# Will this change to a Trainium2 kernel pass its check?

The kernel runs 3 model parts in a row (tinyllama, hgrn, minicpm2) on the 8 cores of one Trainium2 chip. It is written with Tile and Bass and kept as a source tree under src/, which a build step joins into one file. The check builds it, runs it in the instruction-level simulator with the race detector on, and compares the outputs with a reference. The source before the change passes.

## The change

~~~diff
--- a/src/common/stream.py
+++ b/src/common/stream.py
@@ -1,6 +1,6 @@
 from concourse import mybir
 from src.common.ctx import BF16
-RING = 3
+RING = 4
 class Load:
     def __init__(self, name, first, last, pieces):
         self.name, self.first, self.last, self.pieces = name, first, last, pieces
--- a/src/hgrn/plan.py
+++ b/src/hgrn/plan.py
@@ -20,13 +20,13 @@
         pairs = src.rearrange("(j h r) n -> h r j n", h=2, r=192)
         return [(t[:, 0:8], whole[0:128]), (t[0:64, 8:12], pairs[0, 128:192]), (t[64:128, 8:12], pairs[1, 128:192])]
     return [([128, KT, 256], fill)]
-_gate_up = by_ktiles(KT, 1024, 3, lambda ins: [(0, ins["hgrn_w_mgate"]), (512, ins["hgrn_w_mup"])])
+_gate_up = by_ktiles(KT, 1024, 1, lambda ins: [(0, ins["hgrn_w_mgate"]), (512, ins["hgrn_w_mup"])])
 LOADS = [
-    Load("wg2", "upA", "gatesB", by_ktiles(KT, 640, 4, lambda ins: [(0, ins["hgrn_w_f"]), (256, ins["hgrn_w_u"]), (448, ins["hgrn_w_y"])])),
+    Load("wg2", "upA", "gatesB", by_ktiles(KT, 640, 2, lambda ins: [(0, ins["hgrn_w_f"]), (256, ins["hgrn_w_u"]), (448, ins["hgrn_w_y"])])),
     Load("wp2", "upA", "proj2B", rows_192("hgrn_w_o_own")),
-    Load("wgu2", "upA", "proj3", _gate_up[:1]),
-    Load("wgu2_rest", "gatesA", "proj3", _gate_up[1:]),
-    Load("wd2", "upA", "proj3", by_ktiles(4, 1536, 2, lambda ins: [(0, ins["hgrn_w_mdown"])])),
+    Load("wgu2", "upA", "proj3", _gate_up[:3]),
+    Load("wgu2_rest", "gatesA", "proj3", _gate_up[3:]),
+    Load("wd2", "gatesB", "proj3", by_ktiles(4, 1536, 1, lambda ins: [(0, ins["hgrn_w_mdown"])])),
 ]
 def join_ends(cx):
     for t in cx.stream.arrived["wg2"]:
--- a/src/minicpm2/plan.py
+++ b/src/minicpm2/plan.py
@@ -14,7 +14,7 @@
     ("h4", KT * 24 * 2, "up3", "up3"), ("side3", 960, "up3", "up3"), ("hid3", 960, "up3", "up3"), ("hidT3", 192, "up3", "up3"),
     ("part3", 768, "up3", "fin3"), ("y2", 768, "fin3", "fin3"), ("recv3", 6144, "tail", "fin3"),
 ]
-STEP = 6
+STEP = 3
 def _past(name):
     def piece(b):
         def fill(ins, t):
@@ -27,11 +27,11 @@
     return [(t[:], ins["minicpm2_w_down"].rearrange("(k p) n -> p k n", p=120))]
 LOADS = [
     Load("k_past", "upA", "proj2B", _past("minicpm2_k_past")),
-    Load("wq3", "gatesB", "qkv3", by_ktiles(KT, 320, 12, lambda ins: [(at, ins["minicpm2_w_" + x]) for at, x in ((0, "q"), (192, "k"), (256, "v"))])),
-    Load("v_past", "gatesB", "mix", _past("minicpm2_v_past")),
-    Load("wp3", "up2", "proj3", rows_192("minicpm2_w_o_own")),
-    Load("wgu3", "up2", "up3", by_ktiles(KT, 960, 3, lambda ins: [(0, ins["minicpm2_w_gate"]), (480, ins["minicpm2_w_up"])])),
-    Load("wd3", "tail", "up3", [([120, 4, 1536], _down)]),
+    Load("wq3", "gatesB", "qkv3", by_ktiles(KT, 320, 4, lambda ins: [(at, ins["minicpm2_w_" + x]) for at, x in ((0, "q"), (192, "k"), (256, "v"))])),
+    Load("v_past", "up2", "mix", _past("minicpm2_v_past")),
+    Load("wp3", "tail", "proj3", rows_192("minicpm2_w_o_own")),
+    Load("wgu3", "tail", "up3", by_ktiles(KT, 960, 1, lambda ins: [(0, ins["minicpm2_w_gate"]), (480, ins["minicpm2_w_up"])])),
+    Load("wd3", "qkv3", "up3", [([120, 4, 1536], _down)]),
 ]
 EXCHANGES = {
     "m": [("m_full", "", [128, 8, SEQS], BF16), ("m_half", "", [128, 9, SEQS], BF16)],
--- a/src/schedule.py
+++ b/src/schedule.py
@@ -54,7 +54,7 @@
     go(first, second)
     up, scale = mlp1.up_by_rows(cx, A), mlp1.row(cx, A)
     cx.stream.hold(some(up, 1))
-    cx.stream.feed("wd1", "wg2", "wp2", "wgu2", "k_past", "wd2")
+    cx.stream.feed("wd1", "wg2", "wp2", "wgu2", "k_past")
     some(up, 6)
     some(scale, 1)
     some(up, 3)
@@ -93,15 +93,14 @@
     some(up, 1)
     gated = gates.run(cx, B, (0, 1, 2, 3, 4))
     cx.stream.hold(some(gated, 1))
-    cx.stream.feed("v_past", "wq3")
+    cx.stream.feed("wd2", "wq3")
     go(gated, scan.run(cx, B))
     qkv3.prepare(cx)
     down, projected = mlp2.down(cx, A, ANY), project2.run(cx, B, 6)
     some(up, 1)
     go(up)
     cx.stream.hold(some(down, 1))
-    cx.stream.feed("wp3")
-    cx.stream.feed("wgu3", count=2)
+    cx.stream.feed("v_past")
     some(down, 5)
     some(projected, 1)
     cx.spare = (2, 3)
@@ -109,7 +108,7 @@
     go(projected, down, turning)
     tail, scale = mlp2.up(cx, TAIL, B, ANY, early=True), mlp2.row(cx, B)
     cx.stream.hold(some(tail, 1))
-    cx.stream.feed("wgu3", "wd3")
+    cx.stream.feed("wp3", "wgu3")
     go(scale, tail, mlp2.down(cx, TAIL, ANY))
 def minicpm2(cx):
     body = (unit for stage in (mlp2.up(cx, BODY, B, (0, 1, 2)), mlp2.down(cx, BODY, (0, 1, 2))) for unit in stage)
@@ -118,7 +117,8 @@
     go(finish2.reduce(cx, TAIL, B, 6))
     some(body, 1)
     asking = qkv3.run(cx)
-    some(asking, 1)
+    cx.stream.hold(some(asking, 1))
+    cx.stream.feed("wd3")
     some(body, 1)
     go(asking, finish1.store(cx, A, 6))
     scored = scores.run(cx)
--- a/src/tinyllama/mlp.py
+++ b/src/tinyllama/mlp.py
@@ -21,8 +21,7 @@
     hid = _hidden(cx, chunk)
     banks = [cx.bank([128, 2, n], F32, (i,)) for i in range(6)]
     for k in range(KT):
-        if k % 2 == 0:
-            join_ends(cx, k // 2)
+        join_ends(cx, k)
         rhs = x[:, k // 2, (k % 2) * n : (k % 2) * n + n]
         for i in range(6):
             tiles = _tiles(i)
--- a/src/tinyllama/plan.py
+++ b/src/tinyllama/plan.py
@@ -27,12 +27,12 @@
     return [(t[0:64, 0], ins["tinyllama_w_down"][640:704])]
 def _pad(nc, t):
     nc.vector.memset(t[64:128, 0], 0.0)
-_down = by_ktiles(5, 2048, 2, lambda ins: [(0, ins["tinyllama_w_down"][0:640])])
+_down = by_ktiles(5, 2048, 1, lambda ins: [(0, ins["tinyllama_w_down"][0:640])])
 LOADS = [
     Load("wkv_raw", "in", "qkv", [([128, 2, KT, 64], _kv_piece)]),
     Load("wq", "in", "qkv", [([128, 4, 256], _p_major("tinyllama_w_q", 4)(k)) for k in range(0, KT, 4)]),
-    Load("wo1", "in", "proj", by_ktiles(KT, 256, 8, lambda ins: [(0, ins["tinyllama_w_o"])])),
-    Load("wgu1", "in", "upB", by_ktiles(KT, 2 * HIDDEN + 64, 2, lambda ins: [(0, ins["tinyllama_w_gate"]), (HIDDEN + 64, ins["tinyllama_w_up"])])),
+    Load("wo1", "in", "proj", by_ktiles(KT, 256, 4, lambda ins: [(0, ins["tinyllama_w_o"])])),
+    Load("wgu1", "in", "upB", by_ktiles(KT, 2 * HIDDEN + 64, 1, lambda ins: [(0, ins["tinyllama_w_gate"]), (HIDDEN + 64, ins["tinyllama_w_up"])])),
     Load("wd1", "in", "downB", _down + [([128, 1, 2048], _down_last, _pad)]),
 ]
 def join_ends(cx, piece):
~~~

## Review

The diff raises RING from 3 to 4 in src/common/stream.py and reshapes many Load entries. What does stream.py do with RING, with a Load's first and last, and with hold, feed and arrived?

~~~text
$ cat -n src/common/stream.py | sed -n '1,75p'
1	from concourse import mybir
2	from src.common.ctx import BF16
3	RING = 3
4	class Load:
5	    def __init__(self, name, first, last, pieces):
6	        self.name, self.first, self.last, self.pieces = name, first, last, pieces
7	    def buffers(self):
8	        out = []
9	        for i, (shape, *_) in enumerate(self.pieces):
10	            size = 2
11	            for n in shape[1:]:
12	                size *= n
13	            out.append((f"{self.name}.{i}", size, self.first, self.last))
14	        return out
15	class Stream:
16	    def __init__(self, cx, loads):
17	        self.cx, self.turn, self.gate = cx, 0, None
18	        self.loads = {load.name: load for load in loads}
19	        self.arrived = {load.name: [] for load in loads}
20	        self.ring = [cx.tc.alloc_semaphore(f"weights{i}") for i in range(RING)]
21	    def feed(self, *names, count=None):
22	        for name in names:
23	            todo = self.loads[name].pieces[len(self.arrived[name]) :]
24	            for shape, fill, *prepare in todo[:count]:
25	                self._start(name, shape, fill, *prepare)
26	    def hold(self, instruction):
27	        self.gate = instruction
28	    def _start(self, name, shape, fill, prepare=None):
29	        cx, semaphore = self.cx, self.ring[self.turn % RING]
30	        self.turn += 1
31	        tile = cx.tile(f"{name}.{len(self.arrived[name])}", shape, BF16)
32	        parts = fill(cx.ins, tile)
33	        if prepare is not None:
34	            prepare(cx.nc, tile)
35	        with cx.tc.tile_critical(name="load", done={(semaphore, 16 * len(parts)): [tile]}):
36	            section = cx.tc.active_crit_inst
37	            for dst, src in parts:
38	                cx.nc.sync.dma_start(out=dst, in_=src).then_inc(semaphore, 16)
39	        if self.gate is not None:
40	            how = mybir.DependencyInfo(mybir.DependencyClass.Sync, mybir.DependencyReason.DATA)
41	            cx.tc.add_manual_dep(section, self.gate.ins.name, how, reason="weights held for an exchange")
42	            self.gate = None
43	        self.arrived[name].append(tile)
44	    def ktile(self, name, k, *more):
45	        for tile in [tile for load in (name, *more) for tile in self.arrived[load]]:
46	            if k < tile.shape[1]:
47	                return tile[:, k, :]
48	            k -= tile.shape[1]
49	        raise IndexError((name, k))
50	def by_ktiles(count, columns, chunk, parts):
51	    def piece(k, n):
52	        def fill(ins, t):
53	            out = []
54	            for at, src in parts(ins):
55	                src = src.rearrange("(kt p) n -> p kt n", p=128)[:, k : k + n]
56	                out.append((t[:, :, at : at + src.shape[2]], src))
57	            return out
58	        return [128, n, columns], fill
59	    return [piece(k, min(chunk, count - k)) for k in range(0, count, chunk)]
~~~

Stream._start (lines 28-43) takes semaphore turn % RING, makes a tile by load name and index, and issues each part on nc.sync with an increment of 16; Load.buffers gives each piece a first and last phase. Who turns those phases into addresses, who reads arrived pieces by index, and where are the phase names listed?

~~~text
$ grep -rnE 'buffers\(|arrived\[|ktile\(|join_ends|"gatesB"|TIMELINE|timeline|STEP|RING|alloc_semaphore|stream\.(hold|feed)' src
src/minicpm2/mlp.py:11:            nc.tensor.matmul(ps[:], lhsT=h[:, k // 2, k % 2, :], rhs=cx.stream.ktile("wgu3", k)[:, at : at + HIDDEN], start=k == 0, stop=k == KT - 1)
src/minicpm2/mlp.py:27:            nc.tensor.matmul(ps[32 * i : 32 * i + SEQS, :], lhsT=hid[:, k, :], rhs=cx.stream.ktile("wd3", k)[:, i * 384 : i * 384 + 384], start=k == 0, stop=k == 3)
src/minicpm2/project.py:9:    targets = [(banks[m][:], lambda k, m=m: cx.stream.ktile("wp3", k)[:, m * 128 : m * 128 + 128]) for m in range(2)]
src/minicpm2/plan.py:17:STEP = 6
src/minicpm2/plan.py:21:            return [(t[:], ins[name].rearrange("b h (p k) e -> p (b h) (k e)", k=BLOCKS)[:, b : b + STEP])]
src/minicpm2/plan.py:22:        return [128, STEP, BLOCKS * 64], fill
src/minicpm2/plan.py:23:    return [piece(b) for b in range(0, SEQS, STEP)]
src/minicpm2/plan.py:25:    return cx.stream.arrived[name][b // STEP][:, b % STEP, k * 64 : k * 64 + 64]
src/minicpm2/plan.py:30:    Load("wq3", "gatesB", "qkv3", by_ktiles(KT, 320, 12, lambda ins: [(at, ins["minicpm2_w_" + x]) for at, x in ((0, "q"), (192, "k"), (256, "v"))])),
src/minicpm2/plan.py:31:    Load("v_past", "gatesB", "mix", _past("minicpm2_v_past")),
src/minicpm2/qkv.py:29:        last = nc.tensor.matmul(ps[:], lhsT=h[:, k // 2, k % 2, :], rhs=cx.stream.ktile("wq3", k), start=k == 0, stop=k == KT - 1)
src/schedule.py:12:BUFFERS = consts.BUFFERS + p1.BUFFERS + p2.BUFFERS + p3.BUFFERS + [b for load in LOADS for b in load.buffers()]
src/schedule.py:43:    cx.stream.feed("wo1", "wgu1")
src/schedule.py:56:    cx.stream.hold(some(up, 1))
src/schedule.py:57:    cx.stream.feed("wd1", "wg2", "wp2", "wgu2", "k_past", "wd2")
src/schedule.py:79:    cx.stream.feed("wgu2_rest")
src/schedule.py:80:    p2.join_ends(cx)
src/schedule.py:95:    cx.stream.hold(some(gated, 1))
src/schedule.py:96:    cx.stream.feed("v_past", "wq3")
src/schedule.py:102:    cx.stream.hold(some(down, 1))
src/schedule.py:103:    cx.stream.feed("wp3")
src/schedule.py:104:    cx.stream.feed("wgu3", count=2)
src/schedule.py:111:    cx.stream.hold(some(tail, 1))
src/schedule.py:112:    cx.stream.feed("wgu3", "wd3")
src/common/arena.py:2:from src.common.timeline import STAGE
src/common/stream.py:3:RING = 3
src/common/stream.py:7:    def buffers(self):
src/common/stream.py:20:        self.ring = [cx.tc.alloc_semaphore(f"weights{i}") for i in range(RING)]
src/common/stream.py:23:            todo = self.loads[name].pieces[len(self.arrived[name]) :]
src/common/stream.py:29:        cx, semaphore = self.cx, self.ring[self.turn % RING]
src/common/stream.py:31:        tile = cx.tile(f"{name}.{len(self.arrived[name])}", shape, BF16)
src/common/stream.py:43:        self.arrived[name].append(tile)
src/common/stream.py:44:    def ktile(self, name, k, *more):
src/common/stream.py:45:        for tile in [tile for load in (name, *more) for tile in self.arrived[load]]:
src/common/consts.py:2:from src.common.timeline import FIRST, LAST
src/common/timeline.py:8:    "gatesB",
src/tinyllama/inputs.py:12:            cx.stream.feed("wkv_raw")
src/tinyllama/inputs.py:13:    cx.stream.feed("wq")
src/tinyllama/inputs.py:33:    raw, wkv = cx.stream.arrived["wkv_raw"][0], cx.tile("wkv", [128, KT, 128], BF16)
src/tinyllama/mlp.py:4:from src.tinyllama.plan import join_ends
(64 lines in all)
~~~

The grep cut off at 40 of 64 lines; it named the address module src/common/arena.py, the phases in src/common/timeline.py and the feeds in src/schedule.py, yet showed no address code. In which order do feeds and stages run in src/schedule.py?

~~~text
$ cat -n src/schedule.py | sed -n '1,80p'
1	from concourse import bass, mybir
2	from src.common import arena, consts, matmul, vectors
3	from src.common.chunks import A, B, BODY, TAIL
4	from src.common.ctx import BF16, F32, Ctx
5	from src.common.exchange import Exchange
6	from src.common.stream import Stream
7	from src.common.weave import run as go, some
8	from src.tinyllama import plan as p1, inputs, qkv as qkv1, attention, project as project1, mlp as mlp1, finish as finish1
9	from src.hgrn import plan as p2, gates, scan, project as project2, mlp as mlp2, finish as finish2
10	from src.minicpm2 import plan as p3, cache, qkv as qkv3, scores, mix, project as project3, mlp as mlp3, finish as finish3
11	LOADS = p1.LOADS + p2.LOADS + p3.LOADS
12	BUFFERS = consts.BUFFERS + p1.BUFFERS + p2.BUFFERS + p3.BUFFERS + [b for load in LOADS for b in load.buffers()]
13	EXCHANGES = p1.EXCHANGES | p2.EXCHANGES | p3.EXCHANGES
14	GROUPS = (
15	    ("mixA", "mixB", "xg1A", "xg1B", "xg1 sums A", "xg1 sums B"),
16	    ("part1A", "y0gA", "y0g sums A"),
17	    ("zA", "part1B", "xg2A", "xg2 sums A", "y0gB", "y0g sums B"),
18	    ("zB", "xg2B", "xg2 sums B", "part2A", "part2T", "x3"),
19	    ("y0A", "m", "part2D", "x4", "y0B", "y1A", "y1B", "y2"),
20	)
21	ORDERED = {getattr(mybir.EngineType, e) for e in ("PE", "Activation", "DVE", "Pool", "SP")}
22	ANY = tuple(range(7))
23	def run(tc, ins, outs):
24	    places = arena.solve(BUFFERS)
25	    with tc.tile_pool(name="arena", bufs=1) as sbuf, tc.psum_pool(name="banks", bufs=1) as psum:
26	        cx = Ctx(tc, dict(ins), outs, sbuf, psum, places)
27	        owned = bass.ds((cx.pid % 6) * 256, 256)
28	        for name in ("hgrn_w_o", "minicpm2_w_o"):
29	            cx.ins[name + "_own"] = cx.ins[name][:, owned]
30	        cx.stream = Stream(cx, LOADS)
31	        with tc.manual_schedule(engines=ORDERED):
32	            start(cx)
33	            hgrn(cx, tinyllama(cx))
34	            minicpm2(cx)
35	            cx.exchange.finish()
36	def start(cx):
37	    consts.warm(cx)
38	    consts.identity(cx, "ident", BF16)
39	    consts.identity(cx, "ident32", F32)
40	    inputs.load(cx)
41	    inputs.load_small(cx)
42	    vectors.load(cx)
43	    cx.stream.feed("wo1", "wgu1")
44	    cx.exchange = Exchange(cx, [[(name, EXCHANGES[name]) for name in group] for group in GROUPS])
45	def tinyllama(cx):
46	    qkv1.run(cx)
47	    consts.build(cx)
48	    attention.run(cx, {1: lambda: attention.send(cx, A), 2: lambda: attention.send(cx, B)})
49	    vectors.turn(cx)
50	    gates.prepare(cx)
51	    first, second = project1.run(cx, A, 0), project1.run(cx, B, 1)
52	    some(first, 1)
53	    some(second, 1)
54	    go(first, second)
55	    up, scale = mlp1.up_by_rows(cx, A), mlp1.row(cx, A)
56	    cx.stream.hold(some(up, 1))
57	    cx.stream.feed("wd1", "wg2", "wp2", "wgu2", "k_past", "wd2")
58	    some(up, 6)
59	    some(scale, 1)
60	    some(up, 3)
61	    go(scale)
62	    some(up, 4)
63	    scale, down = mlp1.row(cx, B), mlp1.down(cx, A, ANY)
64	    some(scale, 1)
65	    go(up)
66	    up = mlp1.up(cx, B, early=True)
67	    some(up, 1)
68	    go(scale)
69	    some(up, 1)
70	    go(down)
71	    return up
72	def hgrn(cx, up):
73	    summed = finish1.reduce(cx, A, 6)
74	    some(up, 2)
75	    some(summed, 1)
76	    some(up, 1)
77	    go(summed)
78	    go(up)
79	    cx.stream.feed("wgu2_rest")
80	    p2.join_ends(cx)
~~~

These lines of src/schedule.py belong together with its second half, where the diff moves wd2, v_past, wp3, wgu3 and wd3. Which stages stand between the feed at line 96, the feeds at lines 103 and 112, and the first readers of those loads?

~~~text
$ cat -n src/schedule.py | sed -n '81,160p'
81	    go(gates.run(cx, A, (0, 1, 2, 3, 4)), scan.run(cx, A))
82	    down, projected = mlp1.down(cx, B, ANY), project2.run(cx, A, 6)
83	    go(down)
84	    turning = cache.turn(cx, lambda: cx.spare)
85	    cx.spare = (2, 3)
86	    some(turning, 6)
87	    go(projected)
88	    summed, up, scale = finish1.reduce(cx, B, 6), mlp2.up(cx, A, A, (0, 1, 4, 5), early=True), mlp2.row(cx, A)
89	    some(summed, 1)
90	    some(scale, 1)
91	    some(up, 1)
92	    go(summed, scale)
93	    some(up, 1)
94	    gated = gates.run(cx, B, (0, 1, 2, 3, 4))
95	    cx.stream.hold(some(gated, 1))
96	    cx.stream.feed("v_past", "wq3")
97	    go(gated, scan.run(cx, B))
98	    qkv3.prepare(cx)
99	    down, projected = mlp2.down(cx, A, ANY), project2.run(cx, B, 6)
100	    some(up, 1)
101	    go(up)
102	    cx.stream.hold(some(down, 1))
103	    cx.stream.feed("wp3")
104	    cx.stream.feed("wgu3", count=2)
105	    some(down, 5)
106	    some(projected, 1)
107	    cx.spare = (2, 3)
108	    some(turning, 4)
109	    go(projected, down, turning)
110	    tail, scale = mlp2.up(cx, TAIL, B, ANY, early=True), mlp2.row(cx, B)
111	    cx.stream.hold(some(tail, 1))
112	    cx.stream.feed("wgu3", "wd3")
113	    go(scale, tail, mlp2.down(cx, TAIL, ANY))
114	def minicpm2(cx):
115	    body = (unit for stage in (mlp2.up(cx, BODY, B, (0, 1, 2)), mlp2.down(cx, BODY, (0, 1, 2))) for unit in stage)
116	    go(finish2.reduce(cx, A, A, 6))
117	    some(body, 1)
118	    go(finish2.reduce(cx, TAIL, B, 6))
119	    some(body, 1)
120	    asking = qkv3.run(cx)
121	    some(asking, 1)
122	    some(body, 1)
123	    go(asking, finish1.store(cx, A, 6))
124	    scored = scores.run(cx)
125	    some(scored, 1)
126	    some(body, 1)
127	    go(scored)
128	    go(mix.run(cx))
129	    go(body, project3.run(cx))
130	    go(finish2.reduce(cx, BODY, B, 2))
131	    matmul.keep_warm(cx, 5120, 3)
132	    up = mlp3.up(cx)
133	    some(up, 1)
134	    go(finish1.store(cx, B, 6), finish2.store(cx, A, 2), finish2.store(cx, B, 0), up, mlp3.down(cx), finish3.run(cx))
~~~

schedule.py showed the feed order, with places solved once at line 24 from every Load's phases and the first reader calls after each feed. Hazards opened: shared bytes, a ring count shared by several loads, SP order blocked by the hold. How does src/common/arena.py place tiles, and may two live ones overlap?

~~~text
$ cat -n src/common/arena.py | sed -n '1,40p'
1	import random
2	from src.common.timeline import STAGE
3	LIMIT = 207 * 1024
4	ALIGN = 32
5	TRIES = 4000
6	def solve(buffers):
7	    rows = []
8	    for name, size, first, last, *slots in buffers:
9	        step, slots = -(-size // ALIGN) * ALIGN, slots[0] if slots else 1
10	        rows.append((step * slots, name, STAGE[first], STAGE[last], step, slots))
11	    assert len({r[1] for r in rows}) == len(rows), "two buffers share a name"
12	    tops = []
13	    for seed in range(TRIES):
14	        shuffle = random.Random(seed)
15	        weight = {r[1]: r[0] * (r[3] - r[2] + 2) * shuffle.uniform(0.4, 1.0) for r in rows}
16	        places, top = _place(sorted(rows, key=lambda r: (-weight[r[1]], r[1])))
17	        if top <= LIMIT:
18	            return places
19	        tops.append(top)
20	    raise AssertionError(f"no room: {min(tops)}; needed by stage {_needed(rows)}")
21	def _place(rows):
22	    placed, places = [], {}
23	    for total, name, first, last, step, slots in rows:
24	        at = 0
25	        for low, high in sorted((o, o + t) for o, t, f, l in placed if f <= last and first <= l):
26	            if at + total <= low:
27	                break
28	            at = max(at, high)
29	        placed.append((at, total, first, last))
30	        places[name] = (at, step, slots)
31	    return places, max(o + t for o, t, _, _ in placed)
32	def _needed(rows):
33	    return {stage: sum(r[0] for r in rows if r[2] <= n <= r[3]) for stage, n in STAGE.items()}
~~~

The placement code of arena.py line 2 imports STAGE from src/common/timeline.py, which the earlier grep showed to list phase names, so arena and timeline must be taken together. In what order do the phases stand, and where do up2, tail, gatesB, qkv3 and mix fall among them?

~~~text
$ cat -n src/common/timeline.py | sed -n '1,40p'
1	NAMES = (
2	    "in", "qkv", "attn", "proj",
3	    "upA",
4	    "upB",
5	    "gatesA",
6	    "downB",
7	    "mid",
8	    "gatesB",
9	    "up2",
10	    "proj2B",
11	    "tail",
12	    "qkv3", "scores", "mix", "proj3",
13	    "up3", "fin3",
14	)
15	STAGE = {name: n for n, name in enumerate(NAMES)}
16	FIRST, LAST = NAMES[0], NAMES[-1]
~~~

arena.solve lets two buffers share bytes only when their phase ranges are disjoint, in a 207 * 1024 limit, and timeline.py orders gatesB, up2, proj2B, tail, qkv3, scores, mix. Open: tiles read outside their phases, index readers after the smaller pieces, and sync-queue blocking. Which lines read pieces by index or issue on nc.sync?

~~~text
$ grep -rnE 'nc\.sync|\.sync\.|arrived\[|past\(|past_|join_ends|"(wgu|wd|wp|wg|wo)[12]"|def tile\(' src
src/minicpm2/mix.py:24:                weights, values = (pT[:, k], past(cx, "v_past", b, k)) if k < BLOCKS else (p_new, new_v[:])
src/minicpm2/plan.py:18:def _past(name):
src/minicpm2/plan.py:24:def past(cx, name, b, k):
src/minicpm2/plan.py:25:    return cx.stream.arrived[name][b // STEP][:, b % STEP, k * 64 : k * 64 + 64]
src/minicpm2/plan.py:29:    Load("k_past", "upA", "proj2B", _past("minicpm2_k_past")),
src/minicpm2/plan.py:31:    Load("v_past", "gatesB", "mix", _past("minicpm2_v_past")),
src/minicpm2/finish.py:20:        nc.sync.dma_start(out=cx.outs[2][:, i * 384 : i * 384 + 384], in_=y[32 * i : 32 * i + SEQS, :])
src/minicpm2/cache.py:11:            blocks = [(k * 128, past(cx, "k_past", 2 * j + two, k)) for k in range(BLOCKS)]
src/schedule.py:43:    cx.stream.feed("wo1", "wgu1")
src/schedule.py:57:    cx.stream.feed("wd1", "wg2", "wp2", "wgu2", "k_past", "wd2")
src/schedule.py:80:    p2.join_ends(cx)
src/common/ctx.py:10:        self.pid = self.nc.sync.partition_id()
src/common/ctx.py:11:    def tile(self, name, shape, dtype, chunk=""):
src/common/stream.py:23:            todo = self.loads[name].pieces[len(self.arrived[name]) :]
src/common/stream.py:31:        tile = cx.tile(f"{name}.{len(self.arrived[name])}", shape, BF16)
src/common/stream.py:38:                cx.nc.sync.dma_start(out=dst, in_=src).then_inc(semaphore, 16)
src/common/stream.py:43:        self.arrived[name].append(tile)
src/common/stream.py:45:        for tile in [tile for load in (name, *more) for tile in self.arrived[load]]:
src/common/vectors.py:15:        queue = nc.sync if name in OWNED else nc.scalar
src/common/vectors.py:21:    nc.sync.dma_start(out=b[:], in_=cx.ins["hgrn_b_o"][bass.ds((cx.pid % 6) * 256, 256)].unsqueeze(0))
src/common/residual.py:42:                nc.sync.dma_start(out=out[g], in_=src[g, :owners])
src/tinyllama/inputs.py:7:    nc.sync.dma_start(out=cx.tile("gain1", [128, KT], BF16)[:], in_=cx.ins["tinyllama_g_a"].rearrange("(p kt) -> p kt", kt=KT))
src/tinyllama/inputs.py:10:        nc.sync.dma_start(out=tile[:], in_=x[t])
src/tinyllama/inputs.py:22:    nc.sync.dma_start(out=t[:], in_=src.rearrange("(t p) d -> p t d", p=128))
src/tinyllama/inputs.py:33:    raw, wkv = cx.stream.arrived["wkv_raw"][0], cx.tile("wkv", [128, KT, 128], BF16)
src/tinyllama/mlp.py:4:from src.tinyllama.plan import join_ends
src/tinyllama/mlp.py:5:W = "wgu1"
src/tinyllama/mlp.py:25:            join_ends(cx, k // 2)
src/tinyllama/mlp.py:55:                nc.tensor.matmul(ps[:, m], lhsT=cx.stream.ktile("wd1", k)[:, at : at + 128], rhs=hid[:, k, :], start=k == 0, stop=k == 5)
src/tinyllama/project.py:12:    targets = [(ps[:, m], lambda k, m=m: cx.stream.ktile("wo1", k)[:, m * 128 : m * 128 + 128]) for m in range(2)]
src/tinyllama/plan.py:34:    Load("wo1", "in", "proj", by_ktiles(KT, 256, 8, lambda ins: [(0, ins["tinyllama_w_o"])])),
src/tinyllama/plan.py:35:    Load("wgu1", "in", "upB", by_ktiles(KT, 2 * HIDDEN + 64, 2, lambda ins: [(0, ins["tinyllama_w_gate"]), (HIDDEN + 64, ins["tinyllama_w_up"])])),
src/tinyllama/plan.py:36:    Load("wd1", "in", "downB", _down + [([128, 1, 2048], _down_last, _pad)]),
src/tinyllama/plan.py:38:def join_ends(cx, piece):
src/tinyllama/plan.py:39:    t = cx.stream.arrived["wgu1"][piece]
src/tinyllama/qkv.py:33:def tile(cx, t):
src/hgrn/gates.py:15:        last = matmul.accumulate(cx, [(ps[name][:], lambda k: cx.stream.ktile("wg2", k)[:, at : at + 128])], ktiles)
src/hgrn/mlp.py:15:            last = matmul.accumulate(cx, [(ps[:, side], lambda k, at=at: cx.stream.ktile("wgu2", k, "wgu2_rest")[:, at : at + 128])], ktiles)
src/hgrn/mlp.py:28:            matmul.accumulate(cx, [(ps[:, m], lambda k, at=at: cx.stream.ktile("wd2", k)[:, at : at + 128])], [(k, hid[:, k, :]) for k in range(4)])
src/hgrn/project.py:10:    targets = [(ps[:, m], lambda k, m=m: cx.stream.ktile("wp2", k)[:, m * 128 : m * 128 + 128]) for m in range(2)]
(46 lines in all)
~~~

The grep showed past dividing by STEP and matmuls taking ktile offsets, so the smaller pieces keep their addressing there; it also showed join_ends in src/tinyllama taking a wgu1 piece by k // 2, which the diff changes to k, and nc.sync users besides the loads, residual.py line 42 among them. Still open: the ring count. What do the libraries say of tile_critical's done, and of a semaphore reused by a later section?

~~~text
$ grep -rnE 'tile_critical|done[:=] ?[{(dD]|done_sem|crit.*semaphore|semaphore.*crit' docs
(library or docs, not printed)
~~~

The grep pointed to docs/trainium-docs/programming-models/02-tile.md, lines 118 to 140, on critical sections, with line 135 on entry waits. What does the page say happens when two sections in flight list the same semaphore, and which waits guard the second?

~~~text
$ cat -n docs/trainium-docs/programming-models/02-tile.md | sed -n '116,176p'
(library or docs, not printed)
~~~

The page's lines 147 and 157 answer it for a semaphore listed in done=: each section's values start from the count at its entry, and a core's own increment is held back until the section before it on that semaphore has its full count, so RING = 4 stays ordered. Diff moves wd3 to qkv3 and wp3, wgu3 to tail. Which tiles end in gatesB, proj2B or tail, how does ctx place tiles, and what do the join helpers write?

~~~text
$ grep -rnE '"(gatesB|proj2B|tail|up2|mid|downB)"\)|"(tail|qkv3|up2)", "|alloc_sbuf|places\[|sbuf\.tile|^KT|SEQS =|(copy|memset|dma_start|transpose)\(.*\bt\[' src
src/minicpm2/config.py:4:KT, OWNERS, PAIRS, BLOCKS = 12, 6, 12, 5
src/minicpm2/plan.py:7:    ("h3", KT * 24 * 2, "qkv3", "qkv3"), ("flat3", 1280, "qkv3", "qkv3"), ("angles3", 128, "up2", "qkv3"),
src/minicpm2/plan.py:8:    ("rot3", 1024, "qkv3", "qkv3", 3), ("turned3", 512, "qkv3", "qkv3"), ("new_v", 128, "up2", "mix"),
src/minicpm2/plan.py:9:    ("qz", 1880, "up2", "scores"), ("own3", 48, "up2", "mix"), ("spread3", 48, "mix", "mix"),
src/minicpm2/plan.py:10:    ("p3", 1284, "scores", "mix"), ("pT3", 720, "mix", "mix"), ("p_new", 144, "up2", "mix"),
src/minicpm2/plan.py:12:    ("m_full", 384, "tail", "proj3"), ("m_half", 448, "tail", "proj3"),
src/minicpm2/plan.py:13:    ("xn3", 192, "proj3", "proj3"), ("sq3", 96, "proj3", "proj3"), ("x4", 100, "proj3", "fin3"), ("x4_all", 832, "tail", "fin3"),
src/minicpm2/plan.py:15:    ("part3", 768, "up3", "fin3"), ("y2", 768, "fin3", "fin3"), ("recv3", 6144, "tail", "fin3"),
src/minicpm2/plan.py:32:    Load("wp3", "up2", "proj3", rows_192("minicpm2_w_o_own")),
src/minicpm2/plan.py:33:    Load("wgu3", "up2", "up3", by_ktiles(KT, 960, 3, lambda ins: [(0, ins["minicpm2_w_gate"]), (480, ins["minicpm2_w_up"])])),
src/minicpm2/plan.py:34:    Load("wd3", "tail", "up3", [([120, 4, 1536], _down)]),
src/common/ctx.py:13:        offset, step, slots = self.places[place]
src/common/ctx.py:20:        t = self.sbuf.tile(list(shape), dtype, offset=offset + (turn % slots) * step, name=f"{name}{turn}")
src/common/arena.py:30:        places[name] = (at, step, slots)
src/common/consts.py:27:    cx.nc.gpsimd.memset(t[:], 0.0)
src/common/consts.py:36:    nc.gpsimd.memset(t[:], 0.0)
src/common/consts.py:42:    nc.gpsimd.memset(t[:], 0.0)
src/common/vectors.py:11:    nc.vector.memset(t[:], 0.0)
src/common/vectors.py:17:        queue.dma_start(out=t[row : row + full, :], in_=v[: full * 128].rearrange("(r c) -> r c", c=128))
src/common/vectors.py:19:            queue.dma_start(out=t[row + full : row + full + 1, : v.shape[0] % 128], in_=v[full * 128 :].rearrange("(r c) -> r c", r=1))
src/common/vectors.py:25:    nc.tensor.transpose(ps[:], t[:], cx["ident"][:COUNT, :COUNT])
src/common/timeline.py:12:    "qkv3", "scores", "mix", "proj3",
src/tinyllama/config.py:3:KT, TT = D // 128, TOKENS // 128
src/tinyllama/inputs.py:22:    nc.sync.dma_start(out=t[:], in_=src.rearrange("(t p) d -> p t d", p=128))
src/tinyllama/plan.py:14:    ("row2", 768, "upA", "upB", 2), ("hid1A", 2304, "upA", "upB"), ("hid1B", 2304, "upA", "downB"),
src/tinyllama/plan.py:15:    ("part1", 6144, "upA", "gatesB"), ("recv1A", 6144, "proj", "upB"), ("recv1B", 6144, "upB", "mid"),
src/tinyllama/plan.py:16:    ("y0", 768, "upB", "up3", 2), ("y0g", 768, "upB", "tail", 2), ("y0g_allA", 6144, "upA", "gatesA"), ("y0g_allB", 6144, "upB", "gatesB"),
src/tinyllama/plan.py:29:    nc.vector.memset(t[64:128, 0], 0.0)
src/tinyllama/plan.py:40:    cx.nc.scalar.copy(t[:, :, HIDDEN : HIDDEN + 64], t[:, :, 2 * HIDDEN :])
src/hgrn/plan.py:6:    ("half_bias", 8, "in", "gatesB"), ("bias_o", 512, "in", "proj2B"), ("ones_row", 384, "in", "proj2B"),
src/hgrn/plan.py:10:    ("z", 384, "gatesA", "mix", 4), ("z_full", 3072, "upB", "proj2B"), ("z_half", 3456, "upB", "proj2B"),
src/hgrn/plan.py:13:    ("part2", 6144, "up2", "up3", 2), ("recv2A", 6144, "gatesB", "proj3"), ("recv2T", 768, "gatesB", "proj3"), ("recv2D", 5376, "tail", "proj3"),
src/hgrn/plan.py:14:    ("y1", 1536, "up2", "fin3"), ("x3", 100, "tail", "up3"), ("x3_all", 832, "gatesB", "qkv3"),
src/hgrn/plan.py:33:        cx.nc.scalar.copy(t[:, :, 192:256], t[:, :, 384:448])
~~~

The grep showed both join helpers copy within one piece, whatever its depth, and named y0g in tinyllama/plan.py line 16 as ending in tail, so wd3 at qkv3 may take its bytes. The diff also gates wd3 on the first unit of qkv3.run. What does that unit yield, and which tiles does it touch?

~~~text
$ cat -n src/minicpm2/qkv.py | sed -n '8,66p'
8	        nc.scalar.dma_start(out=a[:, i, :], in_=cx.ins[name][0].partition_broadcast(SEQS))
9	    nc.gpsimd.memset(cx.tile("qz", [128, 940], BF16)[:], 0.0)
10	    for name, n in (("new_v", 64), ("p_new", ROWS)):
11	        nc.gpsimd.memset(cx.tile(name, [128, n], BF16)[:], 0.0)
12	    own = cx.tile("own3", [ROWS, SEQS], BF16)
13	    nc.gpsimd.memset(own[:], 1.0)
14	    for base, step in ((0, 1), (GROUP - 1, -1)):
15	        nc.gpsimd.affine_select(out=own[:], in_=own[:], compare_op=ALU.is_ge, fill=0.0, base=base, pattern=[[-GROUP * step, SEQS]], channel_multiplier=step)
16	def gained(cx, gathered, gain, name):
17	    h = cx.tile(name, [128, OWNERS, 2, SEQS], BF16)
18	    at = vectors.ROWS[gain]
19	    g = cx["vec"][:, at : at + KT].rearrange("p (c m) -> p c m", m=2).unsqueeze(3).to_broadcast([128, OWNERS, 2, SEQS])
20	    x = gathered[:, :OWNERS, 0:48].rearrange("p c (m t) -> p c m t", m=2)
21	    cx.nc.vector.tensor_tensor(out=h[:], in0=x, in1=g, op=ALU.mult)
22	    sums = norm.total(cx, gathered[0:SEQS, :OWNERS, 48:50].bitcast(F32))
23	    return h, norm.scale_columns(cx, sums[:], D)
24	def run(cx):
25	    nc = cx.nc
26	    h, scale = gained(cx, cx["x3_all"], "minicpm2_g_a", "h3")
27	    ps = cx.bank([SEQS, 320], F32, (0,))
28	    for k in range(KT):
29	        last = nc.tensor.matmul(ps[:], lhsT=h[:, k // 2, k % 2, :], rhs=cx.stream.ktile("wq3", k), start=k == 0, stop=k == KT - 1)
30	    yield last
31	    flat = cx.tile("flat3", [SEQS, 5, 2, 32], F32)
32	    nc.vector.tensor_scalar(out=flat[:], in0=ps[:].rearrange("t (h s e) -> t h s e", s=2, e=32), scalar1=scale[:], scalar2=None, op0=ALU.mult)
33	    nc.gpsimd.tensor_copy(cx["new_v"][:SEQS], flat[:, 4].rearrange("t s e -> t (s e)"))
34	    turned = _rotate(cx, flat)
35	    yield
36	    _place(cx, turned)
37	def _rotate(cx, flat):
38	    nc, a = cx.nc, cx["angles3"]
39	    cos, sin = (a[:, i, :].unsqueeze(1).to_broadcast([SEQS, 8, 32]) for i in range(2))
40	    out = cx.tile("turned3", [SEQS, 4, 2, 32], BF16)
41	    heads = flat[:, 0:4].rearrange("t h s e -> t (h s) e")
42	    straight, crossed = cx.tile("rot3", [SEQS, 4, 2, 32], F32), cx.tile("rot3", [SEQS, 4, 2, 32], F32)
43	    nc.vector.tensor_tensor(out=straight[:].rearrange("t h s e -> t (h s) e"), in0=heads, in1=cos, op=ALU.mult)
44	    nc.vector.tensor_tensor(out=crossed[:].rearrange("t h s e -> t (h s) e"), in0=heads, in1=sin, op=ALU.mult)
45	    nc.vector.tensor_tensor(out=out[:, :, 0], in0=straight[:, :, 0], in1=crossed[:, :, 1], op=ALU.subtract)
46	    nc.vector.tensor_tensor(out=out[:, :, 1], in0=straight[:, :, 1], in1=crossed[:, :, 0], op=ALU.add)
47	    return out
48	def _place(cx, turned):
49	    nc, kT, qz = cx.nc, cx["kT3"], cx["qz"]
50	    ps = cx.bank([64, 4, SEQS], BF16, (1,))
51	    for n in range(4):
52	        transpose.to_bank(cx, ps[:, n, :], [(0, turned[:, n].rearrange("t s e -> t (s e)"))])
53	    for two in range(2):
54	        rows = slice(two * 64, two * 64 + 64)
55	        to = qz[rows, two * 3 : two * 3 + 936].rearrange("p (j r) -> p j r", r=78)[:, :, 0:3]
56	        src = ps[:, 0:3, two::2].rearrange("p g j -> p j g")
57	        nc.vector.tensor_scalar(out=to, in0=src, scalar1=0.125, scalar2=None, op0=ALU.mult)
58	        nc.vector.tensor_copy(kT[rows, :, 640], ps[:, 3, two::2])
~~~

Line 30 of qkv.py yields the last matmul on wq3, fed at line 96, ahead of wd3, so the gate looks backward. Overlaps remain, among them wd3 against y0g ending in tail, and wp3 or wgu3 against tiles ending in proj2B. Which lines read y0g, z_full, z_half, bias_o and ones_row, and what else ends in tail?

~~~text
$ grep -rnE 'y0|"(tail|proj2B)", [0-9]|"(tail|proj2B)"\)|z_full|z_half|z_\{|_full"|_half"|bias_o|ones_row|def store|in_=src\[g|\+ "g"' src
src/minicpm2/mix.py:39:    cx.exchange.send_192("m", cx["m_full"], cx["m_half"], mA[:], mB[:])
src/minicpm2/project.py:11:        matmul.accumulate(cx, [target], ktiles(cx["m_full"], cx["m_half"]))
src/minicpm2/plan.py:12:    ("m_full", 384, "tail", "proj3"), ("m_half", 448, "tail", "proj3"),
src/minicpm2/plan.py:37:    "m": [("m_full", "", [128, 8, SEQS], BF16), ("m_half", "", [128, 9, SEQS], BF16)],
src/schedule.py:16:    ("part1A", "y0gA", "y0g sums A"),
src/schedule.py:17:    ("zA", "part1B", "xg2A", "xg2 sums A", "y0gB", "y0g sums B"),
src/schedule.py:19:    ("y0A", "m", "part2D", "x4", "y0B", "y1A", "y1B", "y2"),
src/common/norm.py:11:    guess, y0 = cx.tile("tiny", shape, I32), cx.tile("tiny", shape, I32)
src/common/norm.py:13:    nc.vector.tensor_scalar(out=y0[:], in0=guess[:], scalar1=-1.0, scalar2=float(0x5F1FFFF9), op0=ALU.mult, op1=ALU.add)
src/common/norm.py:14:    y = y0[:].bitcast(F32)
src/common/consts.py:20:    ("sq", 768, "proj", "tail", 2),
src/common/consts.py:40:    nc.vector.memset(cx.tile("ones_row", [1, 192], BF16)[:], 1.0)
src/common/vectors.py:20:    b = cx.tile("bias_o", [1, 256], BF16)
src/common/residual.py:26:def store(cx, name, cols, chunk, out, owners, ring):
src/common/residual.py:42:                nc.sync.dma_start(out=out[g], in_=src[g, :owners])
src/tinyllama/plan.py:16:    ("y0", 768, "upB", "up3", 2), ("y0g", 768, "upB", "tail", 2), ("y0g_allA", 6144, "upA", "gatesA"), ("y0g_allB", 6144, "upB", "gatesB"),
src/tinyllama/plan.py:48:        "y0g": [("y0g_all", c.name, every, BF16)],
src/tinyllama/plan.py:49:        "y0g sums ": [("sums_all", "y0g" + c.name, [8, c.n], F32)],
src/tinyllama/plan.py:50:        "y0": [("dram", "y0" + c.name, [8, c.n // c.groups, c.groups * 256], BF16)],
src/tinyllama/finish.py:5:    y = cx.tile("y0", [128, 2, n], BF16, chunk.name)
src/tinyllama/finish.py:7:    residual.gather_with_gain(cx, chunk, y[:], "hgrn_g_a", "y0g")
src/tinyllama/finish.py:8:    sq = cx.tile("sq", [128, 2, n], BF16, "y0g" + chunk.name)
src/tinyllama/finish.py:11:    residual.send_sums(cx, chunk, "y0g")
src/tinyllama/finish.py:13:def store(cx, chunk, bank):
src/tinyllama/finish.py:14:    residual.store(cx, "y0", cx["y0" + chunk.name], chunk, cx.outs[0], 8, (bank,))
src/hgrn/gates.py:4:COLUMNS = {"f0": 0, "u0": 256, "f1u1": 128, "y0": 448, "y1": 512}
src/hgrn/gates.py:9:    x, n = cx["y0g_all" + chunk.name], chunk.n
src/hgrn/gates.py:12:    scale = norm.gathered_row(cx, cx["sums_ally0g" + chunk.name][:OWNERS], chunk.groups, D, "row3", (7,), chunk.name)
src/hgrn/gates.py:25:    glu.silu_scaled(cx, ps["y0"][:], row[:], sides[0][:])
src/hgrn/project.py:5:    nc, y, n = cx.nc, cx["y0" + chunk.name], chunk.n
src/hgrn/project.py:9:        nc.tensor.matmul(ps[:, m], lhsT=cx["bias_o"][:, m * 128 : m * 128 + 128], rhs=cx["ones_row"][:, :n], start=False, stop=False)
src/hgrn/project.py:11:    last = matmul.accumulate(cx, targets, ktiles(cx["z_full" + chunk.name], cx["z_half" + chunk.name]), first=False)
src/hgrn/plan.py:6:    ("half_bias", 8, "in", "gatesB"), ("bias_o", 512, "in", "proj2B"), ("ones_row", 384, "in", "proj2B"),
src/hgrn/plan.py:10:    ("z", 384, "gatesA", "mix", 4), ("z_full", 3072, "upB", "proj2B"), ("z_half", 3456, "upB", "proj2B"),
src/hgrn/plan.py:37:        "z": [("z_full", c.name, [128, 8, c.n], BF16), ("z_half", c.name, [128, 9, c.n], BF16)],
src/hgrn/finish.py:20:def store(cx, chunk, bank):
src/hgrn/scan.py:15:    cx.exchange.send_192("z" + chunk.name, cx["z_full" + chunk.name], cx["z_half" + chunk.name], sent[0][:], sent[1][:])
~~~

The grep answered in part: line 7 of tinyllama/finish.py passes the name y0g to residual.gather_with_gain, z_full, z_half, bias_o and ones_row are read in hgrn/project.py, and sq in consts.py line 20 also ends in tail; the readers of sq in hgrn/finish.py were not shown. Does the check agree that the later starts of wp3, wgu3 and wd3 and the deeper ring are safe?

## Verdict

1. The change splits weights into smaller pieces, starts wd2, v_past, wp3, wgu3 and wd3 in later phases, and uses four ring semaphores.
2. Ring: stream.py 29-38 lists each section's own count in done=. For a listed semaphore the Tile page says that counts start at section entry and that a core's own increment waits for the full count of the section before. RING = 4 stays ordered.
3. Index readers: past divides by STEP (plan.py 24-25), ktile subtracts piece depths, wgu2 plus wgu2_rest still split after three k-tiles, and both join helpers copy inside one piece. mlp.py now joins piece k at k.
4. Gates: the new hold takes the last wq3 matmul (qkv.py 27-30). wq3 is fed at schedule.py 96, ahead of wd3, so no forward wait appears.
5. Overlap: arena.py 25 separates buffers whose phases meet. wp3 and wgu3 may reuse proj2B bytes; the project2 run for B and turning end at line 109, before line 112. v_past starts after gates B end at line 97. wd2 is fed at 96, before mlp2.down at 99.
6. Room: lifetimes only shrink and piece bytes add up as before; the greedy search likely fits, though it was not computed.
7. The weightiest risk is wd3 reusing bytes of sq or y0g, which end in tail. finish1.reduce ends at line 92 and the tail reduce at 118, before wd3. Whether the BODY reduce at line 130 uses sq was not read; that stays open, likely harmless.

Forecast: passes.

## The check

~~~text
tile_stack_tinyllama_hgrn_minicpm2.py: 41 modules, 1388 lines
Relative error of output 0 in the simulator: 4.647e-03
Relative error of output 1 in the simulator: 6.338e-03
Relative error of output 2 in the simulator: 6.594e-03
1 passed
~~~

## What the pass rests on

The check passed, with relative errors near 5e-03 to 7e-03. It gave no reason, and the use of sq for the BODY reduce stays unread. The wgu1 pieces became one k-tile deep, so each now needs a join of its own. Do the lines around join_ends in src/tinyllama/mlp.py read the 64 joined columns of every piece?

~~~text
$ cat -n src/tinyllama/mlp.py | sed -n '1,60p'
1	from src.common import glu, matmul, norm
2	from src.common.ctx import ALU, BF16, F32
3	from src.tinyllama.config import D, KT
4	from src.tinyllama.plan import join_ends
5	W = "wgu1"
6	def _tiles(i):
7	    return [(0, 640)] if i == 5 else [(0, i * 128), (1, 768 + i * 128)]
8	def row(cx, chunk):
9	    return norm.gathered_row(cx, cx["sums_allxg1" + chunk.name][:], chunk.groups, D, "row2", (7,), chunk.name)
10	def _hidden(cx, chunk):
11	    hid = cx.tile("hid1", [128, 6, chunk.n], BF16, chunk.name)
12	    cx.nc.gpsimd.memset(hid[64:128, 5, :], 0.0)
13	    return hid
14	def _gated(cx, i, ps, row, hid):
15	    if i == 5:
16	        glu.gated_split(cx, ps[:, 0], row[:], hid[0:64, 5, :])
17	    else:
18	        glu.gated_pair(cx, ps[:], row[:], hid[:, i, :])
19	def up_by_rows(cx, chunk):
20	    x, n = cx["xg1_all" + chunk.name], chunk.n
21	    hid = _hidden(cx, chunk)
22	    banks = [cx.bank([128, 2, n], F32, (i,)) for i in range(6)]
23	    for k in range(KT):
24	        join_ends(cx, k)
25	        rhs = x[:, k // 2, (k % 2) * n : (k % 2) * n + n]
26	        for i in range(6):
27	            tiles = _tiles(i)
28	            for side, at in tiles:
29	                start, stop = k == 0 and side == 0, k == KT - 1 and side == tiles[-1][0]
30	                last = cx.nc.tensor.matmul(banks[i][:, side], lhsT=cx.stream.ktile(W, k)[:, at : at + 128], rhs=rhs, start=start, stop=stop)
31	        yield last
32	    for i in range(6):
33	        _gated(cx, i, banks[i], cx["row2" + chunk.name], hid)
34	def up(cx, chunk, early=False):
35	    x, n = cx["xg1_all" + chunk.name], chunk.n
36	    hid = _hidden(cx, chunk)
37	    ktiles = [(k, x[:, k // 2, (k % 2) * n : (k % 2) * n + n]) for k in range(KT)]
38	    for i in range(6):
39	        ps = cx.bank([128, 2, n], F32, (6, 0, 1, 2, 3, 4, 5))
40	        for side, at in _tiles(i):
41	            last = matmul.accumulate(cx, [(ps[:, side], lambda k, at=at: cx.stream.ktile(W, k)[:, at : at + 128])], ktiles)
42	        if early and i == 0:
43	            yield
44	        _gated(cx, i, ps, cx["row2" + chunk.name], hid)
45	        yield last
46	def down(cx, chunk, ring):
47	    nc, hid, n = cx.nc, cx["hid1" + chunk.name], chunk.n
48	    part = cx.tile("part1", [128, 8, 2, n], BF16)
49	    for s in range(8):
50	        ps = cx.bank([128, 2, n], F32, ring)
51	        for m in range(2):
52	            at = s * 256 + m * 128
53	            for k in range(6):
54	                nc.tensor.matmul(ps[:, m], lhsT=cx.stream.ktile("wd1", k)[:, at : at + 128], rhs=hid[:, k, :], start=k == 0, stop=k == 5)
55	        (nc.scalar.copy if s % 2 else nc.vector.tensor_copy)(part[:, s], ps[:])
56	        yield
57	    recv = cx["recv1" + chunk.name]
58	    cx.exchange.send("part1" + chunk.name, [(recv[:], part[:].rearrange("p s m t -> p s (m t)"), "R p S f -> S p R f")], form="rearrange")
~~~

The helper's other side: the earlier grep showed a scalar copy at line 40 of src/tinyllama/plan.py into columns HIDDEN to HIDDEN + 64, and loads that start at HIDDEN + 64. Does anything else in that file write those 64 columns of a wgu1 piece?

~~~text
$ cat -n src/tinyllama/plan.py | sed -n '1,60p'
1	from src.common.chunks import A, B
2	from src.common.ctx import BF16, F32
3	from src.common.stream import Load, by_ktiles
4	from src.tinyllama.config import HIDDEN, KT
5	BUFFERS = [
6	    ("x", 4096, "in", "qkv", 3), ("x_own", 1536, "in", "proj"), ("junk", 4096, "in", "qkv"), ("h1", 12288, "in", "qkv"),
7	    ("sums1", 12, "in", "qkv"), ("gain1", 32, "in", "qkv"), ("wkv", 4096, "in", "qkv"),
8	    ("angles", 768, "in", "qkv", 2), ("turned", 1536, "qkv", "attn", 2), ("row1", 1536, "qkv", "qkv"),
9	    ("raw_kv", 768, "qkv", "attn"), ("raw_q", 1536, "qkv", "attn"), ("rot", 1024, "attn", "attn", 6),
10	    ("qT", 1536, "qkv", "attn"), ("kT", 768, "qkv", "attn"), ("v", 384, "qkv", "attn"),
11	    ("p", 768, "attn", "attn", 7), ("pT", 768, "attn", "attn", 5),
12	    ("mixT", 768, "attn", "upA", 2), ("mix_all", 6144, "in", "proj", 2),
13	    ("xn1", 1536, "proj", "mid", 2), ("xg1", 768, "proj", "upB", 2), ("xg1_allA", 6144, "in", "upA"), ("xg1_allB", 6144, "in", "upB"),
14	    ("row2", 768, "upA", "upB", 2), ("hid1A", 2304, "upA", "upB"), ("hid1B", 2304, "upA", "downB"),
15	    ("part1", 6144, "upA", "gatesB"), ("recv1A", 6144, "proj", "upB"), ("recv1B", 6144, "upB", "mid"),
16	    ("y0", 768, "upB", "up3", 2), ("y0g", 768, "upB", "tail", 2), ("y0g_allA", 6144, "upA", "gatesA"), ("y0g_allB", 6144, "upB", "gatesB"),
17	]
18	def _p_major(name, chunk):
19	    def piece(k):
20	        def fill(ins, t):
21	            return [(t[:], ins[name].rearrange("(p kt) n -> p kt n", kt=KT)[:, k : k + chunk])]
22	        return fill
23	    return piece
24	def _kv_piece(ins, t):
25	    return [(t[:, i], ins["tinyllama_w_" + x].rearrange("(p kt) n -> p kt n", kt=KT)) for i, x in enumerate("kv")]
26	def _down_last(ins, t):
27	    return [(t[0:64, 0], ins["tinyllama_w_down"][640:704])]
28	def _pad(nc, t):
29	    nc.vector.memset(t[64:128, 0], 0.0)
30	_down = by_ktiles(5, 2048, 1, lambda ins: [(0, ins["tinyllama_w_down"][0:640])])
31	LOADS = [
32	    Load("wkv_raw", "in", "qkv", [([128, 2, KT, 64], _kv_piece)]),
33	    Load("wq", "in", "qkv", [([128, 4, 256], _p_major("tinyllama_w_q", 4)(k)) for k in range(0, KT, 4)]),
34	    Load("wo1", "in", "proj", by_ktiles(KT, 256, 4, lambda ins: [(0, ins["tinyllama_w_o"])])),
35	    Load("wgu1", "in", "upB", by_ktiles(KT, 2 * HIDDEN + 64, 1, lambda ins: [(0, ins["tinyllama_w_gate"]), (HIDDEN + 64, ins["tinyllama_w_up"])])),
36	    Load("wd1", "in", "downB", _down + [([128, 1, 2048], _down_last, _pad)]),
37	]
38	def join_ends(cx, piece):
39	    t = cx.stream.arrived["wgu1"][piece]
40	    cx.nc.scalar.copy(t[:, :, HIDDEN : HIDDEN + 64], t[:, :, 2 * HIDDEN :])
41	def _half(c):
42	    every = [128, 8, 2 * c.n]
43	    return {
44	        "mix": [("mix_all", c.name, every, BF16)],
45	        "xg1": [("xg1_all", c.name, every, BF16)],
46	        "xg1 sums ": [("sums_all", "xg1" + c.name, [8, c.n], F32)],
47	        "part1": [("recv1", c.name, every, BF16)],
48	        "y0g": [("y0g_all", c.name, every, BF16)],
49	        "y0g sums ": [("sums_all", "y0g" + c.name, [8, c.n], F32)],
50	        "y0": [("dram", "y0" + c.name, [8, c.n // c.groups, c.groups * 256], BF16)],
51	    }
52	EXCHANGES = {name + c.name: tiles for c in (A, B) for name, tiles in _half(c).items()}
~~~

mlp.py line 7 reads columns 640 to 768 for i == 5, and plan.py line 35 loads leave columns 704 to 768 to the copy at line 40, with nothing else in that file writing them. This patch restores the old join cadence on the new one-k-tile pieces. Does a matmul then read an unjoined piece?

join_ends fills columns HIDDEN to HIDDEN + 64 of one wgu1 piece. Pieces are now one k-tile deep, so piece k needs its join before the i == 5 matmul of k-tile k in up_by_rows. With the old cadence, k-tile 1 is read by the i == 5 matmul before piece 1 is joined at k == 2, and the later half of the pieces is not joined by this loop. The kernel should fail because a matmul reads columns of a tile that nothing wrote.

~~~diff
--- a/src/tinyllama/mlp.py
+++ b/src/tinyllama/mlp.py
@@ -21,7 +21,8 @@
     hid = _hidden(cx, chunk)
     banks = [cx.bank([128, 2, n], F32, (i,)) for i in range(6)]
     for k in range(KT):
-        join_ends(cx, k)
+        if k % 2 == 0:
+            join_ends(cx, k // 2)
         rhs = x[:, k // 2, (k % 2) * n : (k % 2) * n + n]
         for i in range(6):
             tiles = _tiles(i)
~~~

Bad read: the build likely goes through, and the simulator should stop at the i == 5 matmul of k-tile 1 in up_by_rows, mlp.py line 31 after the patch, on uninitialized bytes of wgu1 piece 1.

~~~text
tile_stack_tinyllama_hgrn_minicpm2.py: 41 modules, 1389 lines
E   concourse.bass_interp.WorkerFailure: Worker process crashed during simulation: 1 (exit code 1), 2 (exit code 1), 3 (exit code 1), 4 (exit code 1), 5 (exit code 1), 6 (exit code 1), 7 (exit code 1), 8 (exit code 1)
E   Worker 1 raised RuntimeError: Attempt to read data for sbuf tensor wgu1.10_195 (id: 28) accessed memory that's partially uninitialized [len(self.mem_ids) = 476]
E   caused by RuntimeError: in instruction I-6660: OpDebugInfo(OpDebugInfoData { op_name: None, tensorizer_id: None, filename: Some("tile_stack_tinyllama_hgrn_minicpm2.py"), lineno: Some(748), bass_funcname: Some("tinyllama_mlp__up_by_rows"), kernel_name: Some("test_tile_stack_tinyllama_hgrn_minicpm2:timed_kernel"), 
E   (The other workers' errors are in this exception's `raised`, and on stderr.)
1 failed
~~~

## Why

The change cuts the wgu1 load in src/tinyllama/plan.py into pieces one k-tile deep. Its loads leave columns HIDDEN to HIDDEN + 64 to the scalar copy in join_ends. The changed up_by_rows in src/tinyllama/mlp.py calls join_ends(cx, k) before the matmuls of k-tile k; the one for i == 5 reads those columns. This version passed. With only the old cadence restored, the simulator stopped in up_by_rows on a partially uninitialized read of wgu1.10_195, likely piece 1. The runs do not isolate the ring of four semaphores or the new phases and feeds of wd2, v_past, wp3, wgu3 and wd3. In these runs up_by_rows held where each wgu1 piece was joined before its first matmul there, and failed where one-k-tile pieces kept a join cadence made for two.

Read before the verdict: src/common/stream.py:1-75, src/schedule.py:1-80, src/schedule.py:81-160, src/common/arena.py:1-40, src/common/timeline.py:1-40, docs/trainium-docs/programming-models/02-tile.md:116-176, src/minicpm2/qkv.py:8-66.
